# Will this change to a Trainium2 kernel pass its check?

The kernel runs 4 model parts in a row (falcon, t5enc, olmo, t5dec) on the 8 cores of one Trainium2 chip. It is written with Tile and Bass and kept as a source tree under src/, which a build step joins into one file. The check builds it, runs it in the instruction-level simulator with the race detector on, and compares the outputs with a reference. The source before the change passes.

## The change

~~~diff
--- a/src/common/exchange.py
+++ b/src/common/exchange.py
@@ -7,6 +7,7 @@
 ROWS = dict(repeat="R p f -> S (R p) f")
 SPREAD = dict(repeat="R (i j) f -> S (R i) (j f)", sizes={"i": 16, "j": 8})
 TO_OWNERS = dict(rearrange="R (S t) c -> S (t R) c")
+TO_COLUMNS = dict(rearrange="R p S f -> S p R f")
 class Group:
     def __init__(self, slot):
         self.slot, self.due, self.sources = slot, [0] * N_CORES, [[] for _ in range(N_CORES)]
--- a/src/olmo/layer.py
+++ b/src/olmo/layer.py
@@ -15,7 +15,7 @@
 )
 from src.olmo.oproj import o_project, x_part, y_norm, y_parts
 from src.olmo.plan import (
-    GATE_UP_EARLY, IN_FLIGHT, PLAN, SLOTS, attention_tiles, down_loads, gate_up_loads, landing_tiles,
+    GATE_UP_EARLY, GATE_UP_LATE, IN_FLIGHT, PLAN, SLOTS, attention_tiles, down_loads, gate_up_loads, landing_tiles,
     make_late_matrices, make_matrices, name_slots, o_loads, qkv_loads, table_loads,
 )
 from src.olmo.qkv import (
@@ -32,11 +32,6 @@
     def early(self):
         def attention(behind):
             self.stream(qkv_loads(self), behind=behind, name="olmo_qkv")
-        def attention(behind):
-            self.stream(qkv_loads(self), behind=behind, name="olmo_qkv")
-        def hidden(_):
-            self.gate_up = gate_up_loads(self)
-            self.stream(self.gate_up[:GATE_UP_EARLY], in_flight=IN_FLIGHT, name="olmo_gate_up")
         return attention, lambda _: make_matrices(self), lambda _: self.stream(o_loads(self), name="olmo_o")
     @contextmanager
     def exchange(self, also, slots):
@@ -48,6 +43,8 @@
     def qkv(self, x):
         self.x, self.xown = x.tiles, x.own
         attention_tiles(self)
+        self.gate_up = gate_up_loads(self)
+        self.stream(self.gate_up[:GATE_UP_EARLY], in_flight=IN_FLIGHT, name="olmo_gate_up")
         self.nc.scalar.preload_act_table_set("natural_log_exp_and_others")
         transpose_x(self, 0, (4, 5, 6, 7))
         q0 = self.bank(0, [P, CW], F32, "q0")
@@ -68,11 +65,10 @@
         send_statistics(self, 6)
         project(self, v[0], "w_v", 0, range(4, KD))
         evacuate(self, "act", self.v[0][:], v[0][:])
-    def attention(self, fill):
-        fill(0, 7)
+    def attention(self, fill, finish):
+        fill(0, 7, 3)
+        finish(2)
         qk_scales(self, 6)
-        self.gate_up = gate_up_loads(self)
-        self.stream(self.gate_up[:GATE_UP_EARLY], behind=self.ex.arrived["ssq"], name="olmo_gate_up")
         for i in range(NT):
             scale_keys(self, i)
         for i in range(NT):
@@ -111,27 +107,30 @@
         make_late_matrices(self)
     def output_projection(self, fill):
         x_part(self, 0, (0, 1, 2, 3))
-        fill(1, 6)
-        fill(2, 7)
+        fill(1, 6, 7)
+        fill(2, 6, 7)
         o_project(self, 0, (4, 5))
         o_project(self, 1, (4, 5))
         x_part(self, 1, (6, 7))
-        fill(3, 5)
+        fill(3, 4, 5)
+        fill(4, 4, 5)
         x_part(self, 1, (4,), first=2)
-        fill(4, 5)
-        loads = [*self.gate_up[GATE_UP_EARLY:], *down_loads(self)]
-        self.stream(loads, behind=self.ex.arrived["y0"], in_flight=IN_FLIGHT, name="olmo_down")
+        loads = self.gate_up[GATE_UP_EARLY:GATE_UP_LATE]
+        self.stream(loads, behind=self.ex.arrived["y0"], in_flight=IN_FLIGHT, name="olmo_gate_up")
         keep_warm_in(self, self.x2ps[1, 0][:], 3)
-    def hidden(self, store_late, load_next):
+    def hidden(self, finish, store_late, load_next):
         y_norm(self, 0)
         y_parts(self, 0)
         x_part(self, 1, (5,), first=3)
-        store_late()
         early, late = range(0, 4), range(4, 8)
         gate_up_open(self, early)
         gate_up(self, early, range(0, 2), slice(0, P))
         y_norm(self, 1)
         y_parts(self, 1)
+        finish(3, 4, 5)
+        loads = [*self.gate_up[GATE_UP_LATE:], *down_loads(self)]
+        self.stream(loads, in_flight=IN_FLIGHT, name="olmo_down")
+        store_late()
         gate_up(self, early, range(0, 2), slice(P, T))
         gate_up_open(self, late)
         gate_up(self, late, range(0, 2))
--- a/src/olmo/plan.py
+++ b/src/olmo/plan.py
@@ -13,11 +13,11 @@
     "mix_all0": 32, "mix_all1": 36, "y_all0": 40, "y_all1": 44.125, "y_own0": 48.25, "y_own1": 48.78125, "ssq_all": 49.5,
     "xT": 58, **{f"{name}{i}": 66 + 4 * i + n for n, name in enumerate(TABLES) for i in range(NT)},
     "wd0": 58, "wd1": 66, "wd2": 148, "wd3": 196,
-    "sel4": 90.78125,
+    "sel4": 202,
     "ang": 163.0625, "gq": 203.5, "gk": 204, "ga": 95, "gm": 95.5,
     "wo0": 91, "wo1": 81.75, "late": 96,
-    **{f"w{name}{n}": at + 4 * j for n, at in enumerate((50, 124, 132, 140, 96, 104)) for j, name in enumerate("gu")},
-    "wg6": 116, "wu6": 156,
+    **{f"w{name}{n}": at + 4 * j for n, at in enumerate((50, 140, 96, 104)) for j, name in enumerate("gu")},
+    "wg4": 112, "wu4": 132, "wg5": 124, "wu5": 136, "wg6": 116, "wu6": 156,
 }
 SHELVES = ((0, 20), (74, 76))
 PLAN = Plan(PLACES, SHELVES)
@@ -25,7 +25,7 @@
 SLOTS = 7
 LATE_SLOTS = 2
 IN_FLIGHT = 4
-GATE_UP_EARLY = 2
+GATE_UP_EARLY, GATE_UP_LATE = 4, 10
 def name_slots(ex):
     for name in ("ssq", "mix0", "mix1", "y1"):
         ex.slot(name)
--- a/src/schedule.py
+++ b/src/schedule.py
@@ -41,11 +41,11 @@
         with stage("olmo.qkv"):
             olmo.qkv(x)
         with stage("olmo.attention"):
-            olmo.attention(t5enc.late_rows)
+            olmo.attention(t5enc.late_rows, t5enc.finish_rows)
         with stage("olmo.output_projection"):
             olmo.output_projection(t5enc.late_rows)
         with stage("olmo.hidden"):
-            olmo.hidden(store_late=t5enc.store_late_rows, load_next=t5dec.load_first)
+            olmo.hidden(t5enc.finish_rows, t5enc.store_late_rows, load_next=t5dec.load_first)
         with stage("olmo.down_product"):
             olmo.down_product(load_more=t5dec.load_more)
         with stage("olmo.final_rows"):
--- a/src/t5enc/config.py
+++ b/src/t5enc/config.py
@@ -18,7 +18,7 @@
         "g_m": (ALL8,),
         "w_gate": (None, ALL8),
         "w_up": (None, ALL8),
-        "w_down": (None, ALL8),
+        "w_down": (ALL8, None),
     }
 START = """
     T0 U0 T1 U1 T2 K0 K1 R0 E0 R1 U2 E1 T3 K2 R2 E2 U3 T4 K3 R3 U4 E3 T5 K4 R4 K5 E4 U5 R5 E5 Q0 V0
@@ -31,8 +31,8 @@
     A8 M3 A9 N4 P10 Y3 P11 X1 M4 A10 A11 F0.0 N5 O2 O3 M5
 """
 FEED_FORWARD = """
-    F0.1 X2 F0.2 F0.3 X3 O4 O5 X4 F0.4 X5 I0 Z0 G1 Z1 G2 Z2 L1 G3 Z3 D0 D1 W0 W1 L0 G4
+    F0.1 X2 F0.2 F0.3 X3 O4 O5 X4 F0.4 X5 I0 G1 G2 D0 D1 L1 G3 W0 W1 Z0 Z1 L0 G4
 """
-LATE = "Z4 G5 Z5 D2 L2"
-LATE_ROWS = ((4, 0, 256), (5, 0, 128), (3, 0, 128), (5, 128, 256), (3, 128, 256))
+LATE = "G5 D2 L2"
+LATE_ROWS = ((3, 0, 4), (4, 0, 2), (4, 2, 4), (5, 0, 2), (5, 2, 4))
 
--- a/src/t5enc/ffn.py
+++ b/src/t5enc/ffn.py
@@ -1,13 +1,14 @@
 from src.common.arena import flat
+from src.common.exchange import TO_COLUMNS
 from src.common.handover import rows_to_owners
 from src.common.hw import CW, P, tokens
 from src.common.order import let_sync_see
-from src.common.products import accumulate, evacuate, gelu, onto_every, onto_tokens, times, times_rows
+from src.common.products import evacuate, gelu, onto_every, plus, times, times_rows, transpose_blocks
 from src.common.sections import gated_section
 from src.t5enc.config import HANDED, NF, NT
 from src.t5enc.oproj import ffn_columns
-from src.t5enc.plan import N_GU, N_OUT, N_SEND, hid_view, mix_view, out_view, slots, ssq_group, xy_view
-from src.t5enc.qkv import two_halves
+from src.t5enc.plan import CHUNK, CHUNKS, N_GU, N_OUT, mix_view, out_view, part_view, slots, ssq_group, xy_view
+from src.t5enc.qkv import blocks_of, two_halves
 def hidden_products(e, i, j, bank):
     xy, halves = slots(xy_view(e, i)), two_halves(bank)
     for n, w in enumerate((e.w_g, e.w_u)):
@@ -18,7 +19,7 @@
 def gelu_tile(e, j):
     return gelu(e, e.gl[j % N_GU][:], e.gu[j % N_GU][:, 0:P])
 def multiply(e, i, j):
-    out = e.hid[i % N_SEND][:, tokens(j)]
+    out = e.hid[i][:, tokens(j)]
     return times(e, out, e.gl[j % N_GU][:], e.gu[j % N_GU][:, P : 2 * P])
 def ffn_up(e, i, j):
     bank = e.next_bank()
@@ -33,7 +34,7 @@
         s.at("products", NF): [e.w_g, e.w_u, e.xy[i]],
         s.at("scaled", NF): [*banks, rb2],
         s.at("gated", NF): [],
-        s.at("multiplied", NF): [*e.gu, *e.gl, e.hid[i % N_SEND]],
+        s.at("multiplied", NF): [*e.gu, *e.gl, e.hid[i]],
     }
     hooks = {}
     if i + 1 < NT:
@@ -44,38 +45,37 @@
         scale=lambda j: scale_hidden(e, i, j, banks[j]), gate=lambda j: gelu_tile(e, j),
         multiply=lambda j: multiply(e, i, j), buffers=N_GU, lag=1, hooks=hooks,
     )
-def group_of(i):
-    return f"ffn{i % 2}"
-def send_hid(e, i):
-    if i in (2, 3):
-        e.ex.settle(group_of(i))
-    e.spread("hid", i, hid_view(e, i), e.hid[i % N_SEND][:], settle=group_of(i))
-    e.nc.gpsimd.nop()
-    e.ex.covered(e.arrive("hid", i, [hid_view(e, i)]), ("hid", i))
-    e.hid_ex[i] = e.ex
-def down(e, i, lo, hi, bank=None):
-    bank = bank or e.next_bank()
-    for m in range(lo // P, hi // P):
-        residual = [(e.xyraw[:, m, tokens(i)], e.consts.ident[:])]
-        e.products(bank[:, tokens(m)], residual, first=m == lo // P, last=False, skip_group_check=True)
-    hidden = onto_tokens(slots(hid_view(e, i)), e.w_d[:, :, lo:hi], range(8 * NF))
-    covered = lambda product: e.hid_ex[i].covered(product, ("hid", i))
-    accumulate(e, bank[:, lo:hi], hidden, first=False, each=covered, skip_group_check=True)
-    evacuate(e, "act", e.outp[i % N_OUT][:, lo:hi], bank[:, lo:hi])
-def send_out(e, i, lo, hi):
-    src = e.outp[i % N_OUT][:, lo:hi]
+def down(e, i, chunks):
+    part = e.part[i % 2]
+    for n in chunks:
+        bank, cols = e.next_bank(), slice(n * CHUNK, (n + 1) * CHUNK)
+        e.products(bank[:], ((e.hid[i][:, tokens(j)], e.w_d[:, j, cols]) for j in range(NF)))
+        evacuate(e, ("act", "dve")[n % 2], part[:, cols], bank[:])
+    if n == CHUNKS - 1:
+        e.ex.gather(("part", i), part_view(e, i), part[:].rearrange("p (s c) -> p s c", c=CW), **TO_COLUMNS)
+        residual = blocks_of(e.next_bank(), 2)
+        transpose_blocks(e, residual, [e.xyraw[:, m, tokens(i)] for m in range(2)])
+        evacuate(e, "act", two_halves(e.outp[i % N_OUT]), residual)
+def add_parts(e, i):
+    half, landed, out = e.sums, part_view(e, i), e.outp[i % N_OUT]
+    e.ex.covered(plus(e, half[:], landed[:, 0:4, :], landed[:, 4:8, :]), ("part", i))
+    plus(e, half[:, 0:2, :], half[:, 0:2, :], half[:, 2:4, :])
+    plus(e, half[:, 0, :], half[:, 0, :], half[:, 1, :])
+    plus(e, out[:], half[:, 0, :], out[:])
+    let_sync_see(e, [landed], one_by_one=True)
+def send_out(e, i):
+    src = e.outp[i % N_OUT][:]
     if i < HANDED:
-        e.spread("out", i, out_view(e, i)[:, :, lo:hi], src, settle=group_of(i))
-        rows_to_owners(e.ex, ("own", i), e.own_rows[:, i, :], src, settle=group_of(i))
+        e.spread("out", i, out_view(e, i), src)
+        e.arrive("out", i, [out_view(e, i)])
+        rows_to_owners(e.ex, ("own", i), e.own_rows[:, i, :], src)
         return
-    e.ex.to_rank0(("rows", i), out_view(e, i), [(slice(lo, hi), src)], own=True, settle="rows", last=hi == CW)
+    e.ex.to_rank0(("rows", i), out_view(e, i), [(slice(0, CW), src)], own=True, settle="rows")
 def store_out(e, i):
-    if i < HANDED:
-        e.arrive("out", i, [out_view(e, i)], hold=True)
     e.store(e.out[i * P : (i + 1) * P, :], flat(out_view(e, i)))
     if i == NT - 1:
         return
-    seen = [out_view(e, i)] + [hid_view(e, i)] * (i < HANDED)
+    seen = [out_view(e, i)]
     if i == 0:
         seen += [mix_view(e, n) for n in range(NT)] + [t[:] for t in (*e.xy, *e.ssq)]
     let_sync_see(e, seen, one_by_one=True)
--- a/src/t5enc/layer.py
+++ b/src/t5enc/layer.py
@@ -11,11 +11,11 @@
 from src.t5enc.config import (
     ATTENTION, DH, FEED_FORWARD, HANDED, HAND_OVER, LATE, LATE_ROWS, NF, NT, START,
 )
-from src.t5enc.ffn import down, ffn_unit, ffn_up, send_hid, send_out, store_out
+from src.t5enc.ffn import add_parts, down, ffn_unit, ffn_up, send_out, store_out
 from src.t5enc.oproj import ffn_columns, ffn_row, ffn_stats, project_o, residual_t, send_xy
 from src.t5enc.plan import (
-    O_BANK, PLAN, PT_BANKS, RINGS, SCRATCH, SLOTS, S_BANKS, ZONE, attention_tiles, bias_loads, down_loads,
-    LATE_HID, exchange_tiles, first_tiles, gain_loads, hid_view, mix_view, out_view, qkv_loads, up_loads,
+    CHUNKS, O_BANK, PLAN, PT_BANKS, RINGS, SCRATCH, SLOTS, S_BANKS, ZONE, attention_tiles, bias_loads, down_loads,
+    exchange_tiles, first_tiles, gain_loads, mix_view, out_view, part_view, qkv_loads, up_loads,
 )
 from src.t5enc.qkv import project_qk, project_v, row_broadcast, row_stats, transpose_x
 class Encoder(Layer):
@@ -55,7 +55,7 @@
         self.s = [self.bank(n, (P, 1024)) for n in S_BANKS]
         run(ATTENTION, self._attention_steps())
     def feed_forward(self, *load_next):
-        self.load_next, self.hid_ex = load_next, {}
+        self.load_next = load_next
         banks = [self.bank(n) for n in range(8)]
         self.pt_bank, self.o_bank = [banks[n] for n in PT_BANKS], banks[O_BANK]
         steps = self._attention_steps() | self._feed_forward_steps()
@@ -65,17 +65,21 @@
         run(FEED_FORWARD, steps)
         return Handed([out_view(self, i) for i in range(HANDED)], own=self.own_rows)
     def late_landings(self):
-        return [*(hid_view(self, i) for i in LATE_HID), *(out_view(self, i) for i in range(HANDED, NT))]
+        late = range(HANDED, NT)
+        return [*(self.tile(f"part_in{i}", [P, 8, CW]) for i in late), *(out_view(self, i) for i in late)]
     def late(self, ex):
         self.ex = ex
         run(LATE, self._feed_forward_steps())
-    def late_rows(self, n, bank):
+    def late_rows(self, n, *banks):
         i, lo, hi = LATE_ROWS[n]
+        self.next_bank = Ring(self.bank(b) for b in banks).next
         with self.nc.named_scope("t5enc.late_rows"):
-            down(self, i, lo, hi, self.bank(bank))
-            send_out(self, i, lo, hi)
-        if n == len(LATE_ROWS) - 1:
-            let_sync_see(self, [hid_view(self, i) for i in range(HANDED, NT)], one_by_one=True)
+            down(self, i, range(lo, hi))
+    def finish_rows(self, *tiles):
+        with self.nc.named_scope("t5enc.late_rows"):
+            for i in tiles:
+                add_parts(self, i)
+                send_out(self, i)
     def store_late_rows(self):
         for i in range(HANDED, NT):
             store_out(self, i)
@@ -143,17 +147,15 @@
             ffn_unit(self, i)
             if i + 1 < NT:
                 ffn_stats(self, i + 1)
-            if i == 2:
-                self.arrive("xy", NT - 1, [self.xy[NT - 1]], hold=True)
-        def dn(i):
-            down(self, i, 0, CW)
-            send_out(self, i, 0, CW)
+        def rows(i):
+            add_parts(self, i)
+            send_out(self, i)
         def load_down(_):
             self.stream(down_loads(self), behind=self.first_hidden, name="t5enc_down")
         def load(n):
             self.load_next[n](self.ex.arrived.get(("out", 1)))
         return {
-            "F": up, "G": unit, "Z": lambda i: send_hid(self, i), "D": dn, "W": lambda i: store_out(self, i), "L": load,
-            "I": load_down,
+            "F": up, "G": unit, "D": lambda i: down(self, i, range(CHUNKS)), "W": rows, "Z": lambda i: store_out(self, i),
+            "L": load, "I": load_down,
         }
 
--- a/src/t5enc/oproj.py
+++ b/src/t5enc/oproj.py
@@ -21,8 +21,7 @@
 def send_xy(e, i):
     nc = e.nc
     e.spread("xy", i, xy_view(e, i), e.xyp[i % N_XY][:])
-    if i < NT - 1:
-        e.arrive("xy", i, [e.xy[i]])
+    e.arrive("xy", i, [e.xy[i]])
     sq, bank = e.sq[i % N_XY], e.next_bank()
     e.products(bank[:, 0:1], ((sq[:, tokens(m)], e.consts.ones[:, 0:1]) for m in range(2)))
     n = ssq_group(i)
--- a/src/t5enc/plan.py
+++ b/src/t5enc/plan.py
@@ -1,24 +1,27 @@
 from concourse import bass
 from src.common.arena import KB, Plan, flat, view
-from src.common.hw import CW, D, F32, KD, P
+from src.common.hw import CW, D, F32, KD, N_CORES, P
 from src.common.stream import Load, by_partition, by_tile, in_cuts
 from src.t5enc.config import DH, FC, HANDED, HEADS, NB, NF, NT, STRIP, T
 N_SN, N_PB, N_PT = 2, 4, 8
 N_XY = 3
 N_GU = 3
-N_SEND = 3
+CHUNK = 512
+CHUNKS = D // CHUNK
 SSQ_GROUPS = ((0,), (1,), (2, 3), (4, 5))
 N_OUT = 4
 PLACES = {
     **{f"xy{i}": 32 + 4 * i for i in range(NT)},
     "w_k": 92, "w_q": 100, "w_v": 108, "w_d": 96, "ssq_in0": 92, "ssq_in1": 92.5, "ssq_in2": 93, "ssq_in3": 94,
-    "zone": 116, "late_zone": 140.03125, "scratch": 164,
+    "zone": 116, "late_mix": 140.03125, "xyraw": 159.8125, "scratch": 164,
+    **{f"part{n}": 148.03125 + 4 * n for n in range(2)}, **{f"part_in{n}": 116 + 4 * (n - HANDED) for n in range(HANDED, NT)},
     "w_u": 0, "kt": 20, "qt": 23, "rb": 26, "xs": 29, "w_g": 56,
     **{f"bias{h}": 76 + 2.75 * h for h in range(HEADS)},
     "junk": 87, "mixq0": 87, "mixq1": 87.5, "mixt0": 88, "mixt1": 88.5,
     "xyp0": 89, "xyp1": 89.5, "xyp2": 90, "sq0": 90.5, "sq1": 91, "sq2": 91.5,
     "w_o": 188, "v": 196, "xres": 199.0625, "own_rows": 204.5,
-    **{f"hid{n}": 76 + 1.25 * n for n in range(N_SEND)}, **{f"outp{n}": 79.75 + 0.5 * n for n in range(N_OUT)},
+    **{f"hid{n}": (76 if n < 3 else 156.03125 - 3.75) + 1.25 * n for n in range(NT)},
+    **{f"outp{n}": 79.75 + 0.5 * n for n in range(N_OUT)}, "sums": 87,
     **{f"gu{n}": 81.75 + 0.5 * n for n in range(N_GU)}, **{f"gl{n}": 83.25 + 0.25 * n for n in range(N_GU)},
     **{f"rb2_{n}": 84 + 0.5 * n for n in range(2)}, **{f"sst{n}": 85 + 0.5 * n for n in range(2)},
 }
@@ -26,25 +29,24 @@
 PLAN = Plan(PLACES, SHELVES)
 RINGS = dict(start=(3, 4, 5, 6, 7, 0, 1, 2), attention=(3,), hand_over=(4, 5, 6, 7, 3), feed_forward=range(8))
 PT_BANKS, O_BANK, S_BANKS = (0, 1), 2, (4, 6)
-ZONE, LATE_ZONE, HID, XYRAW_O = 24 * KB + 32, 23 * KB, 10 * KB, 20 * KB
+ZONE = 24 * KB + 32
 SN_O = OUT_O = 0
 PB_O = SN_O + N_SN * T * 4
 PT_O = PB_O + N_PB * T * 2
 SCRATCH = PT_O + N_PT * T * 2
-LATE_HID = (NT - 2, NT - 1)
-LATE_SLOTS = len(LATE_HID) + NT - HANDED + 3
-SLOTS = 3 * NT - len(LATE_HID) + len(SSQ_GROUPS) + 2 * HANDED + 2
+LATE_SLOTS = 2 * (NT - HANDED) + 1
+SLOTS = 2 * NT + len(SSQ_GROUPS) + 3 * HANDED
 def slots(landed):
     return flat(landed).rearrange("p (k t) -> p k t", t=P)
 def mix_view(e, i):
-    zone, at = (e.late_zone, HID * i) if i < 2 else (e.zone, 4 * KB * (i - 2))
-    return view(zone, at, [8, 2 * P])
+    zone, at = (e.late_mix, i) if i < 2 else (e.zone, i - 2)
+    return view(zone, 4 * KB * at, [8, 2 * P])
 def xy_view(e, i):
     return e.xy[i][:].rearrange("p (r c) -> p r c", r=8)
-def hid_view(e, i):
-    return view(e.zone if i // 2 % 2 else e.late_zone, HID * (i % 2), [8, NF * P])
 def out_view(e, i):
     return view(e.scratch, OUT_O + 4096 * i, [8, CW])
+def part_view(e, i):
+    return out_view(e, i + HANDED) if i < HANDED else e.t[f"part_in{i}"][:]
 def ssq_group(i):
     return next(n for n, group in enumerate(SSQ_GROUPS) if i in group)
 def ssq_view(e, i):
@@ -56,8 +58,8 @@
     e.tile("g_a", [P, KD])
     e.tile("g_m", [P, 2])
 def attention_tiles(e):
-    e.make(dict(zone=[ZONE // 2], late_zone=[LATE_ZONE // 2], scratch=[SCRATCH // 2]))
-    e.xt, e.xyraw = view(e.zone, 0, [KD, T]), view(e.late_zone, XYRAW_O, [2, T])
+    e.make(dict(zone=[ZONE // 2], late_mix=[2 * 8 * 2 * P], scratch=[SCRATCH // 2], xyraw=[2, T]))
+    e.xt = view(e.zone, 0, [KD, T])
     e.bias = e.numbered("bias", HEADS, [P, STRIP])
     e.make(dict(
         junk=[D], xs=[NT, CW], qt=[2, T], kt=[2, T], v=[NT, HEADS, DH + 1], xres=[2, T], w_o=[KD, CW], w_g=[KD, FC],
@@ -74,10 +76,12 @@
     e.ssq = [e.tile(f"ssq_in{n}", [P, 8 * 32 * len(group)]) for n, group in enumerate(SSQ_GROUPS)]
     e.mixq, e.mixt = e.numbered("mixq", 2, [P, CW]), e.numbered("mixt", 2, [P, 2 * P])
     e.xyp, e.sq = e.numbered("xyp", N_XY, [P, 2 * P]), e.numbered("sq", N_XY, [P, 2 * P])
-    e.tile("w_d", [P, 8 * NF, CW])
+    e.tile("w_d", [P, NF, D])
     e.gu, e.gl = e.numbered("gu", N_GU, [P, 2 * P]), e.numbered("gl", N_GU, [P, P])
     e.rb2 = e.numbered("rb2_", 2, [P, P], F32)
-    e.hid, e.outp = e.numbered("hid", N_SEND, [P, NF * P]), e.numbered("outp", N_OUT, [P, CW])
+    e.hid, e.outp = e.numbered("hid", NT, [P, NF * P]), e.numbered("outp", N_OUT, [P, CW])
+    e.part = e.numbered("part", 2, [P, D])
+    e.tile("sums", [P, N_CORES // 2, CW], F32)
     e.sst = e.numbered("sst", 2, [P, 8 * 32])
     e.tile("own_rows", [P, HANDED, CW])
 def gain_loads(e):
@@ -96,6 +100,6 @@
             loads += in_cuts(t, by_tile(e.ins[name][:, :]), [cut])
     return loads
 def down_loads(e):
-    src, dst = e.ins["w_down"].rearrange("(r p j) n -> p r j n", p=P, j=NF), e.w_d[:].rearrange("p (r j) n -> p r j n", j=NF)
-    return [Load(e.w_d, src[:, lo : lo + 4], dst[:, lo : lo + 4]) for lo in (0, 4)]
+    src = by_partition(e.ins["w_down"][:, :])
+    return [Load(e.w_d, src[:, :, cols], e.w_d[:, :, cols]) for cols in (slice(0, D // 2), slice(D // 2, D))]
 
~~~

## Review

The diff moves sel4 to 202 and re-places the olmo gate and up weights in PLACES of src/olmo/plan.py, and issues four of those loads already in qkv. Which tiles lie at those offsets in the plan, and what size are the weights?

~~~text
$ cat -n src/olmo/plan.py | sed -n '1,80p'
1	from concourse import bass
2	from src.common.arena import Plan, flat, view
3	from src.common.constants import mark, zero_one
4	from src.common.hw import ALU, CW, D, F32, KD, N_CORES, P
5	from src.common.stream import Load, by_tile, on_all, weight
6	from src.olmo.config import F, FT, H, NT, T, YW
7	TABLES = ("ca_q", "sa_q", "ca_k", "sa_k")
8	PLACES = {
9	    "w_q0": 20, "w_q1": 24, "w_k0": 28, "w_k1": 188, "w_v0": 192, "w_v1": 196,
10	    "prob0": 20, "prob1": 21, "qh0": 23, "kh0": 23.5, "qh1": 24, "kh1": 24.5,
11	    "x2T": 20, **{f"hT{m}": 28 + m / 2 for m in range(FT)}, "yn0": 188, "yn1": 192,
12	    **{f"part{i}_{n}": 188 + 4 * i + n for i in range(NT) for n in range(4)},
13	    "mix_all0": 32, "mix_all1": 36, "y_all0": 40, "y_all1": 44.125, "y_own0": 48.25, "y_own1": 48.78125, "ssq_all": 49.5,
14	    "xT": 58, **{f"{name}{i}": 66 + 4 * i + n for n, name in enumerate(TABLES) for i in range(NT)},
15	    "wd0": 58, "wd1": 66, "wd2": 148, "wd3": 196,
16	    "sel4": 90.78125,
17	    "ang": 163.0625, "gq": 203.5, "gk": 204, "ga": 95, "gm": 95.5,
18	    "wo0": 91, "wo1": 81.75, "late": 96,
19	    **{f"w{name}{n}": at + 4 * j for n, at in enumerate((50, 124, 132, 140, 96, 104)) for j, name in enumerate("gu")},
20	    "wg6": 116, "wu6": 156,
21	}
22	SHELVES = ((0, 20), (74, 76))
23	PLAN = Plan(PLACES, SHELVES)
24	BEHIND = {"y0": "ssq", "part0": "mix0", "part1": "mix1", "x": "ssq"}
25	SLOTS = 7
26	LATE_SLOTS = 2
27	IN_FLIGHT = 4
28	GATE_UP_EARLY = 2
29	def name_slots(ex):
30	    for name in ("ssq", "mix0", "mix1", "y1"):
31	        ex.slot(name)
32	    for name, before in BEHIND.items():
33	        ex.share(name, before)
34	def landing_tiles(s):
35	    s.lands(s.tile("ssq_all", [4 * N_CORES, P], F32))
36	    s.mix_all = s.lands(*s.numbered("mix_all", NT, [P, N_CORES, H, P]))
37	    s.y_all = s.lands(*s.numbered("y_all", NT, [P, N_CORES, YW], F32))
38	    s.y_own = s.lands(*s.numbered("y_own", NT, [P, YW], F32))
39	    s.part_all0 = view(flat(s.y_all[0]), 0, [N_CORES, CW])
40	    s.part_all1 = [view(flat(s.y_all[1]), 1024 * n, [512]) for n in range(4)]
41	    s.x_next, s.rows1 = flat(s.mix_all[0]), flat(s.mix_all[1], keep=2)
42	def attention_tiles(s):
43	    s.make(dict(stat=[4], rsc=[4]), F32)
44	    s.make(dict(xT=[KD, T], qT=[H, T], kT=[H, T]))
45	    s.v, s.sm = s.numbered("v", NT, [P, CW]), s.numbered("sm", NT, [P, 8], F32)
46	    s.qr, s.kr = s.numbered("qr", NT, [P, CW], F32), s.numbered("kr", NT, [P, CW], F32)
47	def table_loads(s):
48	    ins, ang = s.ins, s.tile("ang", [P, 2, NT, 64])
49	    gains = [on_all(s.tile(name, [P, CW]), ins[m][:]) for name, m in (("gq", "g_qn"), ("gk", "g_kn"), ("ga", "g_a2"))]
50	    blocks = bass.AP(ins["g_m2"], 0, [[0, P // N_CORES], [CW, N_CORES], [1, CW]])
51	    angles = [Load(ang, by_tile(ins[m][:, :]), ang[:, j, :, :]) for j, m in enumerate(("cos", "sin"))]
52	    return [*gains, Load(s.tile("gm", [P, CW]), blocks), *angles]
53	def qkv_loads(s):
54	    s.w, loads = {}, []
55	    for m in ("w_q", "w_k", "w_v"):
56	        src, s.w[m] = s.ins[m].rearrange("(h p k) n -> h p k n", p=P, k=8), {}
57	        for h in range(2):
58	            t = s.tile(f"{m}{h}", [P, 8, CW])
59	            loads.append(Load(t, src[h]))
60	            s.w[m] |= {8 * h + k: t[:, k, :] for k in range(8)}
61	    return loads
62	def o_loads(s):
63	    return [weight(s, f"wo{n}", [P, KD // 2, CW], "w_o", by_tile, cut) for n, cut in enumerate((slice(0, 8), slice(8, 16)))]
64	def gate_up_loads(s):
65	    s.wgu, s.wgu_tile, loads = {}, {}, []
66	    views = [s.ins[m].rearrange("(r p i) n -> p r i n", p=P, i=2) for m in ("w_gate", "w_up")]
67	    cuts = (0, 1, 2, 3, 4, 5, 6, 8)
68	    for lo, hi in zip(cuts, cuts[1:]):
69	        for j in range(2):
70	            t = s.tile(f"w{'gu'[j]}{lo}", [P, hi - lo, 2, F])
71	            loads.append(Load(t, views[j][:, lo:hi, :, :]))
72	            for r in range(lo, hi):
73	                s.wgu[j, r], s.wgu_tile[j, r] = t[:, r - lo, :, :], t
74	    return loads
75	def down_loads(s):
76	    s.wd = s.numbered("wd", 4, [P, 2, D])
77	    src = by_tile(s.ins["w_down"][:, :])
78	    return [Load(s.wd[q], src[:, 2 * q : 2 * q + 2, :]) for q in range(4)]
79	def make_matrices(s):
80	    each = [dict(base=-4 * r, pattern=[[-1, 4]], step=1) for r in range(N_CORES)]
~~~

Lines 9 to 20 and 53 to 78 placed the tiles: wd3 runs from 196, the offsets 50, 140, 96 and 104 serve wg0 to wu3 (wg0 and wu0 stay where they were), and sel4 now lies inside the span of wd3. Read on from line 79 of the same file: how large is sel4, what fills it, and what else is made beside it?

~~~text
$ cat -n src/olmo/plan.py | sed -n '79,110p'
79	def make_matrices(s):
80	    each = [dict(base=-4 * r, pattern=[[-1, 4]], step=1) for r in range(N_CORES)]
81	    zero_one(s, s.tile("sel4", [4 * N_CORES, 4], F32), *each)
82	def make_late_matrices(s):
83	    blk = s.tile("blk", [P, P], F32)
84	    s.nc.gpsimd.memset(blk[:], 1.0)
85	    mark(s, blk[:], base=0, pattern=[[-8, 16], [0, 8]], step=1, value=0.0, compare=ALU.is_ge)
86	    mark(s, blk[:], base=7, pattern=[[8, 16], [0, 8]], step=-1, value=0.0, compare=ALU.is_ge)
87	    fold = s.tile("fold", [P, P + 8])
88	    s.nc.gpsimd.memset(fold[:], 0.0)
89	    for r in range(N_CORES):
90	        mark(s, fold[:, 8:], base=-P * r, pattern=[[-1, P]], step=8)
~~~

Line 81 gives sel4 as 32 partitions of four F32, filled by zero_one; the engine was not shown. Of the encoder, xres begins at 199.0625 in the diff. Who writes and reads sel4, xres and xyraw, and who defines the helpers for landing and releasing?

~~~text
$ grep -rnE 'sel4|xres|xyraw\[|xyraw"|def (zero_one|lands|let_sync_see|tile|make|free|late_landings|plus|gather|settle|covered|spread|arrive|to_rank0|transpose_blocks|blocks_of|stream|slot|share|stage|rows_to_owners)\b|late_landings' src
src/schedule.py:38:    with olmo.exchange(t5enc.late_landings(), LATE_SLOTS):
src/schedule.py:53:    with t5dec.exchange(olmo.late_landings(), LATE_SLOTS_OLMO):
src/common/products.py:26:def transpose_blocks(layer, out, blocks, ident=None):
src/common/products.py:56:def plus(layer, out, a, b):
src/common/handover.py:12:def rows_to_owners(ex, name, dst, src, settle=None):
src/common/arena.py:17:    def tile(self, name, shape, dtype, at, limit=TOP):
src/common/arena.py:52:    def tile(self, name, shape, dtype=BF, *, place=None, plus=0, bufs=1):
src/common/order.py:8:def let_sync_see(layer, aps, one_by_one=False):
src/common/constants.py:7:def zero_one(owner, tile, *marks, **mark_of):
src/common/routes.py:11:def share(index, width):
src/common/exchange.py:18:    def slot(self, name):
src/common/exchange.py:22:    def share(self, name, other):
src/common/exchange.py:34:    def covered(self, inst, name=None):
src/common/exchange.py:49:    def gather(self, name, dst, src, *, settle=None, **pattern):
src/common/exchange.py:93:    def arrive(self, name, tiles, *, rank=None, hold=False):
src/common/exchange.py:103:    def settle(self, name):
src/common/exchange.py:120:    def to_rank0(
src/common/program.py:37:    def tile(self, name, shape, dtype=BF, **where):
src/common/program.py:44:    def make(self, shapes, dtype=BF):
src/common/program.py:47:    def lands(self, *tiles):
src/common/planner.py:117:    def settle(self, name, group, sent, us, prio):
src/olmo/layer.py:185:    def late_landings(self):
src/olmo/plan.py:16:    "sel4": 90.78125,
src/olmo/plan.py:81:    zero_one(s, s.tile("sel4", [4 * N_CORES, 4], F32), *each)
src/olmo/attention.py:10:    sums_over_ranks(s, ps[:], s.ssq_all[:], s.sel4[:])
src/t5enc/layer.py:28:    def spread(self, kind, i, dst, src, settle=None):
src/t5enc/layer.py:30:    def arrive(self, kind, i, tiles, hold=False):
src/t5enc/layer.py:67:    def late_landings(self):
src/t5enc/plan.py:20:    "w_o": 188, "v": 196, "xres": 199.0625, "own_rows": 204.5,
src/t5enc/plan.py:63:        junk=[D], xs=[NT, CW], qt=[2, T], kt=[2, T], v=[NT, HEADS, DH + 1], xres=[2, T], w_o=[KD, CW], w_g=[KD, FC],
src/t5enc/ffn.py:59:        residual = [(e.xyraw[:, m, tokens(i)], e.consts.ident[:])]
src/t5enc/qkv.py:9:def blocks_of(bank, n=8):
src/t5enc/oproj.py:10:    out = e.xres[:, :, i * P : (i + 3) * P].rearrange("p m (k t) -> p m k t", t=P)
src/t5enc/oproj.py:15:    xy = e.xyraw[:, :, tokens(i)]
src/t5enc/oproj.py:16:    plus(e, xy, two_halves(bank), e.xres[:, :, tokens(i)])
~~~

The grep showed sel4 written at src/olmo/plan.py:81, read at src/olmo/attention.py:10, and xres read at oproj.py:16; the helpers lie in exchange.py, arena.py, order.py and program.py, among others. In ffn.py the diff drops the spread of hid with settle, gathers partial products instead, and spreads out without settle. How do those count and wait?

~~~text
$ cat -n src/common/exchange.py | sed -n '1,80p'
1	from contextlib import contextmanager
2	from concourse import bass
3	from src.common.arena import flat
4	from src.common.hw import ENG, N_CORES, WHOLE_CHIP
5	from src.common.routes import arms, engines_to, mask_of
6	COLUMNS = dict(repeat="R p f -> S p R f")
7	ROWS = dict(repeat="R p f -> S (R p) f")
8	SPREAD = dict(repeat="R (i j) f -> S (R i) (j f)", sizes={"i": 16, "j": 8})
9	TO_OWNERS = dict(rearrange="R (S t) c -> S (t R) c")
10	class Group:
11	    def __init__(self, slot):
12	        self.slot, self.due, self.sources = slot, [0] * N_CORES, [[] for _ in range(N_CORES)]
13	class Exchange:
14	    def __init__(self, tc, cc, number):
15	        self.tc, self.nc, self.cc, self.number = tc, tc.nc, cc, number
16	        self._free, self._slots, self._groups, self._due = iter(cc.sems), {}, {}, {}
17	        self.arrived = {}
18	    def slot(self, name):
19	        if name not in self._slots:
20	            self._slots[name] = next(self._free)
21	        return self._slots[name]
22	    def share(self, name, other):
23	        self._slots[name] = self._slots[other]
24	    def _owe(self, name, counts):
25	        due = self._due.setdefault(name, [0] * N_CORES)
26	        for rank, count in counts:
27	            due[rank] += count
28	    def _group(self, name):
29	        if name not in self._groups:
30	            self._groups[name] = Group(self.slot(("settle", name)))
31	        return self._groups[name]
32	    def _key(self, name):
33	        return f"sent{self.number}" + ("" if name is None else f".{name}")
34	    def covered(self, inst, name=None):
35	        reason = "the arrivals cover this core's own block"
36	        self.tc.declare_no_dep(inst.ins, group=self._key(name), reason=reason)
37	        return inst
38	    def broadcast(self, name, dst, src, *, settle=None, **pattern):
39	        group = self._group(settle) if settle else None
40	        count = self.cc.remote_dma_broadcast_einops(
41	            dst, src, remote_sem=self.slot(name), local_sem=group and group.slot, **pattern
42	        )
43	        self._owe(name, [(rank, count) for rank in range(N_CORES)])
44	        for rank in range(N_CORES) if group else ():
45	            group.due[rank] += self.nc.gpsimd.remote_dma_broadcast_local_sem_inc
46	            group.sources[rank].append(src)
47	        for key in (self._key(None), self._key(name)):
48	            self.tc.add_to_no_dep_group(key, self.cc.last_trigger.ins)
49	    def gather(self, name, dst, src, *, settle=None, **pattern):
50	        self.broadcast(name, dst, src, settle=settle, **pattern)
51	        self.arrive(name, [dst])
52	    def _post(self, arm, name, moves, group):
53	        to = [[(*arm.to(rank, engines), dst) for rank, dst in dsts] for engines, _, dsts in moves]
54	        local = group and group.slot
55	        if len(moves) == 1 and len(to[0]) == 1:
56	            (engines, src, _), [[(pnc, rid, dst)]] = moves[0], to
57	            return self.cc.remote_dma(
58	                dst, src, remote_sem=self.slot(name), local_sem=local, pid=pnc, routing_id=rid,
59	                dma_engine_mask=mask_of(engines),
60	            )
61	        return self.cc.remote_dma_fused(
62	            [
63	                bass.RemoteDMATransfer(
64	                    dma_engine_mask=mask_of(engines), srcs=[src],
65	                    dsts=[bass.Dst(dst, rid=rid, pnc=pnc, write_sem=self.slot(name).sem) for pnc, rid, dst in dsts],
66	                )
67	                for (engines, src, _), dsts in zip(moves, to)
68	            ],
69	            local_sem=local,
70	        )
71	    def send(self, name, plan, *, settle=None, apart=False):
72	        group = self._group(settle) if settle else None
73	        plans = [plan(rank) for rank in range(N_CORES)]
74	        for rank, moves in enumerate(plans):
75	            used = [e for lane, _, _ in moves for e in lane]
76	            assert len(used) == len({*used}), (rank, used)
77	            for lane, src, dsts in moves:
78	                self._owe(name, [(to, len(lane)) for to, _ in dsts])
79	                if group:
80	                    group.due[rank] += len(lane)
~~~

The grep placed arrive at 93, settle at 103 and to_rank0 at 120. What do arrive without hold, to_rank0 without the last argument, and a source sent without settle wait for?

~~~text
$ cat -n src/common/exchange.py | sed -n '81,160p'
81	                    group.sources[rank].append(src)
82	        for arm in arms(self.tc):
83	            if plans[arm.rank]:
84	                sent = self._post(arm, name, plans[arm.rank], group)
85	                if apart:
86	                    self.tc.declare_no_dep(sent.ins, group=self._key(None), reason="it shares no bytes with them")
87	    def deliver(self, name, plan, tiles, **how):
88	        self.send(name, plan, **how)
89	        self.arrive(name, tiles)
90	    @property
91	    def last_send(self):
92	        return self.cc.last_trigger
93	    def arrive(self, name, tiles, *, rank=None, hold=False):
94	        due = self._due[name]
95	        if rank is None:
96	            assert len({*due}) == 1 and due[0], (name, due)
97	        count = due[rank or 0]
98	        marker = self.cc.wait_inc(self.slot(name), count, acquire=[t[:] for t in tiles], block_collective=hold)
99	        if rank is None:
100	            del self._due[name]
101	        self.arrived[name] = marker
102	        return marker
103	    def settle(self, name):
104	        group = self._groups[name]
105	        due, sources = group.due, group.sources
106	        group.due, group.sources = [0] * N_CORES, [[] for _ in range(N_CORES)]
107	        if len({*due}) == 1:
108	            every = []
109	            for ap in (ap for one in sources for ap in one):
110	                if not any(ap is one for one in every):
111	                    every.append(ap)
112	            if due[0]:
113	                self.cc.wait_inc(group.slot, due[0], acquire_for_writing=every, block_collective=True)
114	            return
115	        for arm in arms(self.tc):
116	            if due[arm.rank]:
117	                self.cc.wait_inc(
118	                    group.slot, due[arm.rank], acquire_for_writing=sources[arm.rank], block_collective=True
119	                )
120	    def to_rank0(
121	        self, name, tile, pieces, cuts=((0, N_CORES),), *, store=None, own=False, lanes=None, settle=None,
122	        engines=(ENG.Pool,), last=True,
123	    ):
124	        slot_of = {rank: (name, n) for n, (lo, hi) in enumerate(cuts) for rank in range(lo, hi)}
125	        lanes = lanes or [engines_to(rank, 0) for rank in range(N_CORES)]
126	        group = self._group(settle) if settle else None
127	        senders = range(0 if own else 1, N_CORES)
128	        for rank in senders:
129	            self._owe(slot_of[rank], [(0, len(pieces) * len(lanes[rank]))])
130	            for _, src in pieces if group else ():
131	                group.due[rank] += len(lanes[rank])
132	                group.sources[rank].append(src)
133	        for arm in arms(self.tc, engines):
134	            for cols, src in pieces if arm.rank in senders else ():
135	                move = (lanes[arm.rank], src, [(0, tile[:, arm.rank, cols])])
136	                self._post(arm, slot_of[arm.rank], [move], group)
137	            for n, (lo, hi) in enumerate(cuts) if arm.rank == 0 and last else ():
138	                if any(self._due.get((name, n), ())):
139	                    self.arrive((name, n), [tile[:, lo:hi, :]], rank=0)
140	                if store:
141	                    store(lo, hi)
142	        for n in range(len(cuts)) if last else ():
143	            self._due.pop((name, n), None)
144	    def close(self):
145	        for name in self._groups:
146	            self.settle(name)
147	        assert not self._due, f"never awaited: {self._due}"
148	        assert next(self._free, None) is None, "more slots than names"
149	@contextmanager
150	def opened(program, slots, landings):
151	    tc = program.tc
152	    program.blocks += 1
153	    with tc.collective(replica_groups=WHOLE_CHIP, sems=slots, shared_outs=[t[:] for t in landings]) as cc:
154	        ex = Exchange(tc, cc, program.blocks)
155	        yield ex
156	        ex.close()
157	def gather_slots(ex, name, dst, src, settle=None):
158	    ex.gather(name, flat(dst), flat(src), settle=settle, **SPREAD)
~~~

Exchange lines 38 to 51 and 93 to 118 showed that gather passes no local semaphore unless settle is named, and that in these lines settle is what names sent sources in acquire_for_writing. Open: the reuse of part0 and part1, the landing of parts in out_view, outp reuse, and the sel4 and sums placements. In the library, where do the rules of wait_inc, block_collective and shared_outs lie?

~~~text
$ grep -rnE 'block_collective|acquire_for_writing|shared_outs|def (wait_inc|remote_dma_broadcast_einops|collective|add_to_no_dep_group|declare_no_dep)\b' lib/concourse
(library or docs, not printed)
~~~

The grep pointed to lib/concourse/tile.py, lines 607 to 733, for the rules of sent sources, and to bass.py:811 for the broadcast. By the rules from tile.py 596, who releases a source?

~~~text
$ cat -n lib/concourse/tile.py | sed -n '596,668p'
(library or docs, not printed)
~~~

Tile.py 632 to 644 answered: Tile gives a send without a local semaphore one of its own DMA-complete semaphores, and tracks no completion of a send that has one; reuse of part0, part1 and outp is taken as closed by this. The diff gives late rows bank pairs 7 and 3, 6 and 7, 4 and 5. Which tiles hold those banks in the olmo stages?

~~~text
$ cat -n src/olmo/layer.py | sed -n '42,121p'
42	    def exchange(self, also, slots):
43	        landing_tiles(self)
44	        self.lands(*also)
45	        with self.block(SLOTS + slots):
46	            name_slots(self.ex)
47	            yield
48	    def qkv(self, x):
49	        self.x, self.xown = x.tiles, x.own
50	        attention_tiles(self)
51	        self.nc.scalar.preload_act_table_set("natural_log_exp_and_others")
52	        transpose_x(self, 0, (4, 5, 6, 7))
53	        q0 = self.bank(0, [P, CW], F32, "q0")
54	        project(self, q0, "w_q", 0, range(0, 8))
55	        negated_sines(self)
56	        transpose_x(self, 1, (4, 5, 6, 7))
57	        v = self.vps = [self.bank(4 + i, [P, CW], F32, f"v{i}") for i in range(NT)]
58	        project(self, q0, "w_q", 0, range(8, KD))
59	        sum_squares(self, q0, 0, 0)
60	        for i in range(NT):
61	            rope_tables(self, i, "q", self.gq[:])
62	            rope_tables(self, i, "k", self.gk[:])
63	        rotate(self, q0, "q", 0, self.qr[0])
64	        project_rotate(self, 1, 0, 2)
65	        project_rotate(self, 0, 1, 1)
66	        project_rotate(self, 1, 1, 3)
67	        project(self, v[0], "w_v", 0, range(0, 4))
68	        send_statistics(self, 6)
69	        project(self, v[0], "w_v", 0, range(4, KD))
70	        evacuate(self, "act", self.v[0][:], v[0][:])
71	    def attention(self, fill):
72	        fill(0, 7)
73	        qk_scales(self, 6)
74	        self.gate_up = gate_up_loads(self)
75	        self.stream(self.gate_up[:GATE_UP_EARLY], behind=self.ex.arrived["ssq"], name="olmo_gate_up")
76	        for i in range(NT):
77	            scale_keys(self, i)
78	        for i in range(NT):
79	            scale_queries(self, i)
80	        open_scores(self, 0, (2, 3))
81	        project(self, self.vps[1], "w_v", 1, range(0, 5))
82	        heads_T(self, self.kh0, self.kT, 0, 0, "dve")
83	        heads_T(self, self.qh0, self.qT, 0, 1, "act")
84	        heads_T(self, self.kh1, self.kT, 1, 4, "dve")
85	        heads_T(self, self.qh1, self.qT, 1, 7, "act")
86	        scores(self, 0)
87	        open_scores(self, 1, (6, 0))
88	        scores(self, 1)
89	        row_max(self, 0, 0)
90	        row_max(self, 0, 1)
91	        exponents(self, 0, 0)
92	        exponents(self, 0, 1)
93	        row_max(self, 1, 0)
94	        project(self, self.vps[1], "w_v", 1, range(5, 11))
95	        self.keep_warm(1, 1)
96	        normalize(self, 0, 0)
97	        normalize(self, 0, 1)
98	        exponents(self, 1, 0)
99	        row_max(self, 1, 1)
100	        exponents(self, 1, 1)
101	        probs_T(self, 0, (4, 1))
102	        mix_heads(self, 0, (2, 3))
103	        project(self, self.vps[1], "w_v", 1, range(11, KD))
104	        evacuate(self, "act", self.v[1][:], self.vps[1][:])
105	        self.tile("x2T", [P, KD, T])
106	        self.keep_warm(1, 0)
107	        normalize(self, 1, 0)
108	        normalize(self, 1, 1)
109	        probs_T(self, 1, (4, 5))
110	        mix_heads(self, 1, (6, 7))
111	        make_late_matrices(self)
112	    def output_projection(self, fill):
113	        x_part(self, 0, (0, 1, 2, 3))
114	        fill(1, 6)
115	        fill(2, 7)
116	        o_project(self, 0, (4, 5))
117	        o_project(self, 1, (4, 5))
118	        x_part(self, 1, (6, 7))
119	        fill(3, 5)
120	        x_part(self, 1, (4,), first=2)
121	        fill(4, 5)
~~~

Layer.py lines 57 to 121 show vps of bank 5 held past fill 0, bank 3 last named before it at line 66, and o_project using 4 and 5 before fill 3; those helpers' bodies stay unread. The diff puts sums at 87 over mixq, mixt and xyp. When is each of these encoder tiles made?

~~~text
$ cat -n src/t5enc/plan.py | sed -n '44,101p'
44	def hid_view(e, i):
45	    return view(e.zone if i // 2 % 2 else e.late_zone, HID * (i % 2), [8, NF * P])
46	def out_view(e, i):
47	    return view(e.scratch, OUT_O + 4096 * i, [8, CW])
48	def ssq_group(i):
49	    return next(n for n, group in enumerate(SSQ_GROUPS) if i in group)
50	def ssq_view(e, i):
51	    n = ssq_group(i)
52	    view = e.ssq[n][:].rearrange("p (r k c) -> p r k c", r=8, c=32)
53	    return view[:, :, SSQ_GROUPS[n].index(i), :]
54	def first_tiles(e):
55	    e.w_qkv = e.tiles(("w_q", "w_k", "w_v"), [P, KD, CW])
56	    e.tile("g_a", [P, KD])
57	    e.tile("g_m", [P, 2])
58	def attention_tiles(e):
59	    e.make(dict(zone=[ZONE // 2], late_zone=[LATE_ZONE // 2], scratch=[SCRATCH // 2]))
60	    e.xt, e.xyraw = view(e.zone, 0, [KD, T]), view(e.late_zone, XYRAW_O, [2, T])
61	    e.bias = e.numbered("bias", HEADS, [P, STRIP])
62	    e.make(dict(
63	        junk=[D], xs=[NT, CW], qt=[2, T], kt=[2, T], v=[NT, HEADS, DH + 1], xres=[2, T], w_o=[KD, CW], w_g=[KD, FC],
64	        w_u=[KD, FC], flip=[P], split=[2 * NT], split2=[2 * NT],
65	    ))
66	    e.make(dict(
67	        rb=[T], g_af=[KD], ssx=[NT], rstd=[NT], ssq2=[8 * NT], rstd2=[NT], nmax=[2 * 2 * NT],
68	        rinv=[NT * HEADS],
69	    ), F32)
70	    e.ssqcol = e.numbered("ssqcol", 2, [P, 32])
71	    e.ssqrow = [e.tile(f"ssqrow{n}", [P, 32 * len(group)]) for n, group in enumerate(SSQ_GROUPS)]
72	def exchange_tiles(e):
73	    e.xy = e.numbered("xy", NT, [P, 16 * P])
74	    e.ssq = [e.tile(f"ssq_in{n}", [P, 8 * 32 * len(group)]) for n, group in enumerate(SSQ_GROUPS)]
75	    e.mixq, e.mixt = e.numbered("mixq", 2, [P, CW]), e.numbered("mixt", 2, [P, 2 * P])
76	    e.xyp, e.sq = e.numbered("xyp", N_XY, [P, 2 * P]), e.numbered("sq", N_XY, [P, 2 * P])
77	    e.tile("w_d", [P, 8 * NF, CW])
78	    e.gu, e.gl = e.numbered("gu", N_GU, [P, 2 * P]), e.numbered("gl", N_GU, [P, P])
79	    e.rb2 = e.numbered("rb2_", 2, [P, P], F32)
80	    e.hid, e.outp = e.numbered("hid", N_SEND, [P, NF * P]), e.numbered("outp", N_OUT, [P, CW])
81	    e.sst = e.numbered("sst", 2, [P, 8 * 32])
82	    e.tile("own_rows", [P, HANDED, CW])
83	def gain_loads(e):
84	    columns = e.ins["g_m"][:].rearrange("(m p) -> p m", p=P)
85	    return [Load(e.g_a, e.ins["g_a"][:].rearrange("(p j) -> p j", p=P)), Load(e.g_m, columns)]
86	def qkv_loads(e):
87	    w = [Load(t, by_partition(e.ins[m][:, :])) for t, m in zip(e.w_qkv, ("w_q", "w_k", "w_v"))]
88	    return [w[1], w[0], w[2]]
89	def bias_loads(e):
90	    return [Load(e.bias[h], bass.AP(e.ins["pos_bias"], h * NB, [[1, P], [1, STRIP]])) for h in range(HEADS)]
91	def up_loads(e):
92	    src = e.ins["w_o"][:, :].rearrange("(r p j) n -> p r j n", p=P, j=2)
93	    loads = [Load(e.w_o, src, e.w_o[:].rearrange("p (r j) n -> p r j n", j=2))]
94	    for cut in ((0, 8), (8, 16)):
95	        for t, name in ((e.w_u, "w_up"), (e.w_g, "w_gate")):
96	            loads += in_cuts(t, by_tile(e.ins[name][:, :]), [cut])
97	    return loads
98	def down_loads(e):
99	    src, dst = e.ins["w_down"].rearrange("(r p j) n -> p r j n", p=P, j=NF), e.w_d[:].rearrange("p (r j) n -> p r j n", j=NF)
100	    return [Load(e.w_d, src[:, lo : lo + 4], dst[:, lo : lo + 4]) for lo in (0, 4)]
~~~

Lines 72 to 82 make mixq, mixt, xyp and sq and, by the diff, sums all in exchange_tiles, before any use of them, although sums from 87 covers 87 to 91. The grep gave tile at arena.py:17 and 52. How does the arena treat two tiles made early over the same bytes?

~~~text
$ cat -n src/common/arena.py | sed -n '1,78p'
1	from src.common.hw import BF, F32, P, size_of, width
2	KB = 1024
3	SBUF_BYTES = 212_832
4	CONST_BYTES = 2_112
5	TOP = SBUF_BYTES - CONST_BYTES
6	BANKS, BANK_BYTES = 8, 2048
7	LINE = 32
8	def at_kb(kb):
9	    at = int(kb * KB)
10	    assert at == kb * KB and at % LINE == 0, kb
11	    return at
12	def lines(size):
13	    return -(-size // LINE) * LINE
14	class Arena:
15	    def __init__(self, sbuf, psum):
16	        self.sbuf, self.psum, self.rooms = sbuf, psum, []
17	    def tile(self, name, shape, dtype, at, limit=TOP):
18	        size = width(shape, dtype)
19	        assert 0 <= at and at + size <= limit, f"{name}: {at} + {size} is beyond {limit}"
20	        return self.sbuf.tile(list(shape), dtype, name=name, offset=at)
21	    def bank(self, index, shape=(P, 512), dtype=F32, name="bank"):
22	        assert 0 <= index and index * BANK_BYTES + width(shape, dtype) <= BANKS * BANK_BYTES, (name, index)
23	        return self.psum.tile(list(shape), dtype, name=name, offset=index * BANK_BYTES)
24	    def close(self):
25	        for room in self.rooms:
26	            stale = room.places.keys() - room.taken
27	            assert not stale, f"places that nobody took: {sorted(stale)}"
28	class Ring:
29	    def __init__(self, members):
30	        self.members, self.turn = list(members), -1
31	    def next(self):
32	        self.turn = (self.turn + 1) % len(self.members)
33	        return self.members[self.turn]
34	class Plan:
35	    def __init__(self, places, shelves=(), rings=None):
36	        self.places, self.shelves, self.rings = places, shelves, rings or {}
37	        for lo, hi in shelves:
38	            assert at_kb(lo) < at_kb(hi) <= TOP, (lo, hi)
39	class Room:
40	    def __init__(self, arena, plan):
41	        self.arena, self.plan, self.places = arena, plan, plan.places
42	        self.shelves = [[at_kb(lo), at_kb(hi)] for lo, hi in plan.shelves]
43	        self.rings = {name: Ring(banks) for name, banks in plan.rings.items()}
44	        self.shelved, self.turns, self.taken = {}, {}, set()
45	        arena.rooms.append(self)
46	    def _shelve(self, name, size):
47	        for shelf in self.shelves:
48	            if shelf[0] + size <= shelf[1]:
49	                shelf[0] += size
50	                return shelf[0] - size
51	        raise AssertionError(f"no shelf has {size} bytes for {name}: {self.shelves}")
52	    def tile(self, name, shape, dtype=BF, *, place=None, plus=0, bufs=1):
53	        size, key = lines(width(shape, dtype)), place or name
54	        self.taken.add(key)
55	        if key in self.places:
56	            at = at_kb(self.places[key]) + plus
57	            for lo, hi in self.plan.shelves:
58	                assert at + bufs * size <= at_kb(lo) or at >= at_kb(hi), f"{name} reaches into the shelf {lo}..{hi}"
59	        else:
60	            if key not in self.shelved:
61	                self.shelved[key] = self._shelve(key, bufs * size)
62	            at = self.shelved[key]
63	        if bufs > 1:
64	            at += self.turns.setdefault(key, Ring(range(bufs))).next() * size
65	        return self.arena.tile(name, shape, dtype, at)
66	    def bank(self, key, shape=(P, 512), dtype=F32, name=None):
67	        index = self.rings[key].next() if key in self.rings else key
68	        return self.arena.bank(index, shape, dtype, name or f"bank{index}")
69	def view(tile, offset, shape, dtype=BF):
70	    unit, size = size_of(tile.dtype), width([P, *shape], dtype)
71	    assert offset % unit == 0 and size % unit == 0, (offset, size)
72	    part = tile[:, offset // unit : (offset + size) // unit]
73	    if dtype != tile.dtype:
74	        part = part.bitcast(dtype)
75	    if len(shape) == 1:
76	        return part
77	    names = "abcd"[: len(shape)]
78	    return part.rearrange(f"p ({' '.join(names)}) -> p {' '.join(names)}", **dict(zip(names[1:], shape[1:])))
~~~

Arena lines 17 to 20 and 52 to 65 place tiles at fixed bytes and refuse no overlap between placed tiles (line 58 keeps them out of the shelves); how reads are then ordered they do not show. Parts 0 and 1 land in the scratch of attention. Which letters of the step tables run which encoder steps, and what other shelves and places lie near 202?

~~~text
$ grep -rnE 'SHELVES = |by_partition\(|rearrange=|"[A-Z]": |place="late"|"late"|HANDED, HAND_OVER|HANDED *=|sums_over_ranks|: (199|20[0-9])(\.[0-9]+)?[,}]|"(P|A|X|O|N|R|E)"' src
src/common/stream.py:8:def by_partition(src):
src/common/exchange.py:9:TO_OWNERS = dict(rearrange="R (S t) c -> S (t R) c")
src/common/norms.py:31:def sums_over_ranks(layer, bank, landed, ones):
src/t5dec/project.py:2:from src.common.norms import inv_sqrt, send_sums, sums_over_ranks
src/t5dec/project.py:31:    st.ex.covered(sums_over_ranks(st, ps[:], rows[:], st.consts.ones8[0:N_CORES, :]))
src/t5dec/plan.py:18:SHELVES = ((48, 58), (166, 172), (96, 104))
src/t5dec/memory.py:40:        "T": lambda j: transpose_mem(st, j),
src/t5dec/memory.py:41:        "K": lambda j: k_unit(st, j),
src/t5dec/memory.py:42:        "V": lambda j: v_unit(st, j),
src/t5dec/memory.py:46:        "X": lambda _: own_x_columns(st),
src/t5dec/memory.py:47:        "G": lambda _: small_gains(st),
src/olmo/layer.py:147:        self.tile("late", [P, 4, CW], F32)
src/olmo/final.py:9:        s.ex.broadcast(name, s.part_all1[n][:, cols], part, settle="part", rearrange="R (S t) f -> S (R t) f")
src/olmo/final.py:13:        s.ex.broadcast(name, s.part_all0[b::8, :, :], block, settle="part", rearrange="R (S t) c -> S t R c")
src/olmo/plan.py:17:    "ang": 163.0625, "gq": 203.5, "gk": 204, "ga": 95, "gm": 95.5,
src/olmo/plan.py:18:    "wo0": 91, "wo1": 81.75, "late": 96,
src/olmo/plan.py:22:SHELVES = ((0, 20), (74, 76))
src/olmo/attention.py:5:from src.common.norms import inv_sqrt_on_act, sums_over_ranks
src/olmo/attention.py:10:    sums_over_ranks(s, ps[:], s.ssq_all[:], s.sel4[:])
src/falcon/config.py:12:HANDED = 3
src/falcon/plan.py:15:SHELVES = ((189, 201),)
src/falcon/attention.py:114:    send = lambda: k.ex.deliver(f"mix{s}", plan, [k.mix_in[s]], settle="late")
src/falcon/qkv.py:17:            src = by_partition(k.ins[name][:, :])[:, part * size : (part + 1) * size, :]
src/falcon/oproj.py:50:    send = lambda: k.ex.deliver(f"st{s}", plan, [k.st2[s]], settle="late")
src/t5enc/config.py:10:HANDED = 2
src/t5enc/layer.py:12:    ATTENTION, DH, FEED_FORWARD, HANDED, HAND_OVER, LATE, LATE_ROWS, NF, NT, START,
src/t5enc/layer.py:99:            "T": lambda i: transpose_x(self, i),
src/t5enc/layer.py:100:            "U": lambda i: row_stats(self, i),
src/t5enc/layer.py:101:            "R": lambda i: row_broadcast(self, self.split[:, 2 * i : 2 * i + 2], self.rb[:, tokens(i)]),
src/t5enc/layer.py:102:            "K": lambda i: evacs.append(project_qk(self, 1, i)),
src/t5enc/layer.py:103:            "E": lambda i: evacs.pop(0)(),
src/t5enc/layer.py:104:            "Q": lambda i: project_qk(self, 0, i)(),
src/t5enc/layer.py:105:            "V": lambda b: project_v(self, b)(),
src/t5enc/layer.py:112:            "S": unit,
src/t5enc/layer.py:113:            "P": lambda u: transpose_p(self, u),
src/t5enc/layer.py:114:            "A": lambda u: attend(self, u),
src/t5enc/layer.py:115:            "N": lambda i: normalize(self, i),
src/t5enc/layer.py:116:            "M": lambda i: send_mix(self, i),
src/t5enc/layer.py:117:            "H": lambda i: self.arrive("mix", i, [mix_view(self, i)], hold=True),
src/t5enc/layer.py:118:            "Y": lambda i: residual_t(self, i),
(49 lines in all)
~~~

Lines 113 to 118 map P, A and Y; HANDED is 2, so four late parts take 116 to 132. The output stopped before the encoder's shelves, and by_partition's body was not shown. From that grep into layer.py: which letters run attention and send xy?

~~~text
$ cat -n src/t5enc/layer.py | sed -n '84,159p'
84	        self.consts.make_late()
85	        for col in self.ssqcol:
86	            nc.vector.memset(col[:], 0.0)
87	        nc.vector.memset(self.v[:, :, :, DH : DH + 1], 1.0)
88	        nc.vector.tensor_copy(self.g_af[:], self.g_a[:])
89	    def _late_constants(self):
90	        nc = self.nc
91	        for i in range(NT):
92	            own_columns(self, "gpsimd", self.xs[:, i, :], self.x[i])
93	        for ssq in self.ssq:
94	            nc.gpsimd.memset(ssq[:], 0.0)
95	        zero_one(self, self.flip, base=1 - P, pattern=[[1, P]], step=1)
96	    def _start_steps(self):
97	        evacs = []
98	        return {
99	            "T": lambda i: transpose_x(self, i),
100	            "U": lambda i: row_stats(self, i),
101	            "R": lambda i: row_broadcast(self, self.split[:, 2 * i : 2 * i + 2], self.rb[:, tokens(i)]),
102	            "K": lambda i: evacs.append(project_qk(self, 1, i)),
103	            "E": lambda i: evacs.pop(0)(),
104	            "Q": lambda i: project_qk(self, 0, i)(),
105	            "V": lambda b: project_v(self, b)(),
106	        }
107	    def _attention_steps(self):
108	        def unit(u):
109	            scores(self, u)
110	            softmax(self, u)
111	        return {
112	            "S": unit,
113	            "P": lambda u: transpose_p(self, u),
114	            "A": lambda u: attend(self, u),
115	            "N": lambda i: normalize(self, i),
116	            "M": lambda i: send_mix(self, i),
117	            "H": lambda i: self.arrive("mix", i, [mix_view(self, i)], hold=True),
118	            "Y": lambda i: residual_t(self, i),
119	            "V": lambda b: project_v(self, b)(),
120	            "Q": lambda i: project_qk(self, 0, i)(),
121	            "O": lambda i: project_o(self, i),
122	            "X": lambda i: send_xy(self, i),
123	        }
124	    def _feed_forward_steps(self):
125	        later = [lambda: None]
126	        def up(i, j):
127	            if j == 0:
128	                ffn_columns(self, 0)
129	                ffn_stats(self, 0)
130	            activate, gate = ffn_up(self, i, j)
131	            if j == 0:
132	                ffn_row(self, 0)
133	            later.pop()()
134	            activate()
135	            later.append(gate)
136	            if j == 2:
137	                ffn_columns(self, 1)
138	                ffn_stats(self, 1)
139	            if j == NF - 1:
140	                self.first_hidden = later.pop()()
141	        def unit(i):
142	            ffn_row(self, i)
143	            ffn_unit(self, i)
144	            if i + 1 < NT:
145	                ffn_stats(self, i + 1)
146	            if i == 2:
147	                self.arrive("xy", NT - 1, [self.xy[NT - 1]], hold=True)
148	        def dn(i):
149	            down(self, i, 0, CW)
150	            send_out(self, i, 0, CW)
151	        def load_down(_):
152	            self.stream(down_loads(self), behind=self.first_hidden, name="t5enc_down")
153	        def load(n):
154	            self.load_next[n](self.ex.arrived.get(("out", 1)))
155	        return {
156	            "F": up, "G": unit, "Z": lambda i: send_hid(self, i), "D": dn, "W": lambda i: store_out(self, i), "L": load,
157	            "I": load_down,
158	        }
~~~

Layer.py 113 to 122 show P, A, O and X as steps; X sends xy of tile 2 after A11 in the diff's order. The bodies of project_o, the einops broadcast, by_partition and Tile's overlap tracking were not read and stay open. Weighed against the closed hazards, does the changed kernel pass?

## Verdict

1. The change gathers partial down products instead of hidden rows, and moves tiles and weight loads.
2. Reuse of part0, part1 and outp: settle guarded hid and outp before. Gather (exchange.py:38-51) passes no local semaphore; by tile.py:634-636 Tile then gives the send one of its DMA-complete semaphores. The reuse of part0, part1 and outp is taken as closed.
3. Landing of parts 0 and 1 in out_view(2), out_view(3), the attention scratch: the order has A10, A11, then O2, X2, and D0 after G2, whose products read xy of tile 2 from every core. Likely ordered; the bodies of attend and project_o were not read, so this weighs most.
4. Late parts: HANDED is 2, so part_in fills 116 to 132. They are shared_outs (exchange.py:153), and the ready signal likely waits for the zone's readers. wg5 and wg6 load after finish(3, 4, 5).
5. sel4 at 202: four F32, filled at L1 (plan.py:81), read at attention.py:10. xres ends at 202.0625, read at oproj.py:16, likely in O or X, before L1. wd3 from 196 loads in hidden, after the reader.
6. sums at 87 covers mixq to sq0; its first write, W0, follows X5. Tile likely orders overlaps.
7. Banks: fill 3 takes 4 and 5 after o_project. The evacuation bodies were not read.
8. Slots: 12+4+6 and 2*4+1 likely match the names.
9. Open: the new gather pattern, by_partition, bf16 rounding. Likely sound.

Forecast: passes.

## The check

~~~text
tile_stack_falcon_t5_olmo_t5dec_b.py: 49 modules, 3275 lines
Relative error of output 0 in the simulator: 4.741e-03
Relative error of output 1 in the simulator: 6.383e-03
Relative error of output 2 in the simulator: 7.227e-03
Relative error of output 3 in the simulator: 8.186e-03
1 passed
~~~

## What the pass rests on

The check printed a pass with four outputs under 1e-2 relative error. The buffer choice in view is sel4 at 202, since its former place at 90.78125 lies under sums from 87 to 91. What do the docs say of tiles placed by offset over the same bytes?

~~~text
$ grep -rnE 'offset=|potentially conflicting|overlapping tile|same bytes|tile slot|released|overlap' docs
(library or docs, not printed)
~~~

The grep pointed to docs/trainium-docs/programming-models/02-tile.md, lines 48 to 62, which say that tiles with offsets may share bytes and that a tile's first write waits for the last use of those written before it on these bytes. What happens when a tile is accessed after a later one has written over its bytes: a refusal for deadlock, or a bad read at run time?

~~~text
$ cat -n docs/trainium-docs/programming-models/02-tile.md | sed -n '44,72p'
(library or docs, not printed)
~~~

Lines 48 and 62 of 02-tile.md answered: a first write waits for the last use of tiles written earlier on its bytes, and the page tells of a compile stopped as a deadlock in related cases. What happens when sel4 returns to 90.78125, under sums at 87 to 91?

Placing sel4 at 202 keeps it off the bytes of sums, which take 4 KB from 87 (four by 256 F32). At 90.78125 the L1 step writes sel4 before W0 first writes sums. Tile then makes that write wait for the last use of sel4, the read at src/olmo/attention.py:10. That read follows the encoder rows handed to olmo, which come from sums in add_parts. The kernel should therefore be refused at the build with a cycle of waits on tile slots.

~~~diff
--- a/src/olmo/plan.py
+++ b/src/olmo/plan.py
@@ -13,7 +13,7 @@
     "mix_all0": 32, "mix_all1": 36, "y_all0": 40, "y_all1": 44.125, "y_own0": 48.25, "y_own1": 48.78125, "ssq_all": 49.5,
     "xT": 58, **{f"{name}{i}": 66 + 4 * i + n for n, name in enumerate(TABLES) for i in range(NT)},
     "wd0": 58, "wd1": 66, "wd2": 148, "wd3": 196,
-    "sel4": 202,
+    "sel4": 90.78125,
     "ang": 163.0625, "gq": 203.5, "gk": 204, "ga": 95, "gm": 95.5,
     "wo0": 91, "wo1": 81.75, "late": 96,
     **{f"w{name}{n}": at + 4 * j for n, at in enumerate((50, 140, 96, 104)) for j, name in enumerate("gu")},
~~~

Deadlock at the build: Tile's scheduler should report core 0 waiting for a tile slot, with the first write of sums in add_parts waiting for the release of sel4, whose reader in olmo attention comes later.

~~~text
tile_stack_falcon_t5_olmo_t5dec_b.py: 49 modules, 3275 lines
E   concourse.bass_interp.DeadlockException: Deadlock detected!
E   Tile sums_13654 (needed by I-15594, InstTensorTensor from src/common/products.py:57) is waiting for a slot of tag 'offset=89088 bytes=4096 bufs=1 align_bytes=32' of pool 'arena' (bufs=1); live tiles on the bytes of that tag's free slots: sel4_15358.
E   If tiles on the same bytes must be live at the same time, give one of them other bytes, for example with offset= or a larger ring window.
Core 0 deadlocked waiting for tile slot sums_13654 (space=SB, bytes=524288, tag=Some("offset=89088 bytes=4096 bufs=1 align_bytes=32_arena_95")) in I-15594
(cores stuck: [0]; every core's waits and its program are in check.log)
1 failed
~~~

## Why

The change moves sel4 in src/olmo/plan.py from 90.78125 to 202, off the 4 KB of the new tile sums from 87. In the step order L1 fills sel4, W0 then first writes sums, and src/olmo/attention.py:10 reads sel4 later. By docs/trainium-docs/programming-models/02-tile.md, line 48, the first write of a tile placed with offset= waits for the last use of those written before it on the same bytes. With only sel4 put back, Tile's scheduler refused the build: sums waited for a slot where sel4 was live. The runs isolate no other part of the change. In these runs sel4 passed at 202, and at 90.78125 before sums existed; the build failed where the first write of sums, on shared bytes, stood between the fill and the read of sel4.

Read before the verdict: src/olmo/plan.py:1-80, src/olmo/plan.py:79-110, src/common/exchange.py:1-80, src/common/exchange.py:81-160, lib/concourse/tile.py:596-668, src/olmo/layer.py:42-121, src/t5enc/plan.py:44-101, src/common/arena.py:1-78, src/t5enc/layer.py:84-159.
